# Will this change to a Trainium2 kernel pass its check?

The kernel runs 3 model parts in a row (falcon, hunyuan, whisper) on the 8 cores of one Trainium2 chip. It is written with Tile and Bass and kept as a source tree under src/, which a build step joins into one file. The check builds it, runs it in the instruction-level simulator with the race detector on, and compares the outputs with a reference. The source before the change passes.

## The change

~~~diff
--- a/src/falcon/alibi.py
+++ b/src/falcon/alibi.py
@@ -1,7 +1,10 @@
 from src.common.types import ALU, BF, F32
-from src.falcon.config import E, HEADS, T, V_W
+from src.falcon.config import E, HEADS, K_AUG, T, V_W
 def constant_rows(env, plan, temp):
     nc, g = env.nc, env.nc.gpsimd
+    g.memset(plan.k[E:K_AUG, :, :], 0.0)
+    g.memset(plan.k[E:E + 2, :, :], 1.0)
+    g.memset(plan.q[E:K_AUG, :, :], 0.0)
     slope = env.tile("f_slope", [HEADS, 1], BF, temp)
     env.stream.load(slope[:], env.ins["falcon_slope"][:].unsqueeze(1))
     pos = env.tile("f_pos", [HEADS, T], F32, temp)
@@ -17,7 +20,6 @@
     scratch = nc.dram_tensor("falcon_alibi", [HEADS, 3, T], BF)
     nc.gpsimd.dma_start(out=scratch[:, :, :], in_=parts[:])
     nc.gpsimd.dma_start(out=plan.k[E + 2:E + 5, :, :], in_=scratch[:, :, :].rearrange("h j r -> j h r"))
-    g.memset(plan.k[E:E + 2, :, :], 1.0)
     g.memset(plan.q[E:E + 5, :, :], 1.0)
     g.memset(plan.q[E:E + 2, :, :], 0.0)
     g.memset(plan.v[:, :, :, E:V_W], 1.0)
--- a/src/falcon/config.py
+++ b/src/falcon/config.py
@@ -5,7 +5,7 @@
 KD = D // 128
 MH = HID // 8 // 128
 PIECE = 32
-K_AUG = 69
+K_AUG = 128
 V_W = E + 2
 NEXT_M = 11
 
--- /dev/null
+++ b/src/falcon/fold.py
@@ -0,0 +1,38 @@
+from src.common.types import ACTF, ALU, BF, F32
+from src.falcon.config import E, HEADS, KD
+SCALE = 0.125
+class Fold:
+    def __init__(self, env, cols, bv, small):
+        self.env, self.cols, self.bv = env, cols, bv
+        self.shift = env.tile("f_ba_bf", [128, KD], BF, small)
+        self.bias = env.tile("f_qk_bias", [128, 4], F32, small)
+        self.bv_row = env.tile("f_bv_row", [1, HEADS * E], BF, small)
+        env.nc.vector.tensor_copy(self.shift[:], cols["b_a"])
+    def query_key(self, w, part_tiles, bank, scale_on):
+        env, nc = self.env, self.env.nc
+        ps = env.bank("f_fold_ps", [128, 2], F32, bank)
+        for pair in range(2):
+            for k in range(KD):
+                nc.tensor.matmul(ps[:, pair:pair + 1], part_tiles[k // 8][:, k % 8, 128 * pair:128 * pair + 128], self.shift[:, k:k + 1],
+                                 start=k == 0, stop=k == KD - 1)
+        dst = self.bias[:, 2 * w:2 * w + 2]
+        nc.vector.tensor_tensor(dst, ps[:], self.cols["b_k" if w else "b_q"], ALU.add)
+        if w == 0:
+            nc.vector.tensor_scalar_mul(dst, dst, SCALE)
+        self.gain(part_tiles, scale_on)
+    def value(self, part_tiles, bank, scale_on):
+        env, nc = self.env, self.env.nc
+        ps = env.bank("f_fold_ps", [1, HEADS * E], F32, bank)
+        for k in range(KD):
+            nc.tensor.matmul(ps[:], self.shift[:, k:k + 1], part_tiles[k // 8][:, k % 8, :], start=k == 0, stop=k == KD - 1)
+        nc.vector.tensor_tensor(self.bv_row[:], ps[:], self.bv[:], ALU.add)
+        self.gain(part_tiles, scale_on)
+    def gain(self, part_tiles, scale_on):
+        nc = self.env.nc
+        for k in range(KD):
+            w, g = part_tiles[k // 8][:, k % 8, :], self.cols["g_a"][:, k:k + 1]
+            if scale_on == "act":
+                nc.scalar.activation(w, w, ACTF.Copy, scale=g)
+            else:
+                nc.gpsimd.tensor_scalar(w, w, g, None, ALU.mult)
+
--- a/src/falcon/norm1.py
+++ b/src/falcon/norm1.py
@@ -1,7 +1,6 @@
 from src.common.norms import normalize, row_stats
 from src.common.types import BF
 from src.falcon.config import D, EPS, KD
-ON_DVE = (0, 2, 4, 6, 9, 11, 13)
 class Norm1:
     def __init__(self, env, span):
         self.env = env
@@ -12,7 +11,7 @@
         x = self.env.tile("f_xt", [128, D], BF, self.xt[i % len(self.xt)])
         self.env.nc.sync.dma_start(out=x[:], in_=self.env.ins["falcon_x"][128 * i:128 * i + 128, :])
         return x
-    def run(self, i, x, cols, h, at, banks):
+    def run(self, i, x, h, at, banks):
         env, nc = self.env, self.env.nc
         mean, inv = row_stats(env, x[:], EPS, self.st[i % 2].again(), "f_n1")
         xn = env.tile("f_xn", [128, D], BF, self.xn[i % 2])
@@ -22,8 +21,5 @@
             for j in range(8):
                 k = 8 * half + j
                 nc.tensor.transpose(ps[:, j, :], xn[:, 128 * k:128 * k + 128], env.consts.ident[:])
-            for j in range(8):
-                k = 8 * half + j
-                env.evac.affine(h[:, k, at:at + 128], ps[:, j, :], cols["g_a"][:, k:k + 1], cols["b_a"][:, k:k + 1],
-                                only="dve" if k in ON_DVE else "act")
+            nc.scalar.copy(h[:, 8 * half:8 * half + 8, at:at + 128], ps[:])
 
--- a/src/falcon/qkv.py
+++ b/src/falcon/qkv.py
@@ -1,10 +1,10 @@
 from src.common.types import ACTF, F32
 from src.common.vectors import add_row
 from src.falcon.config import E, HEADS, KD
-SCALE = 0.125
+from src.falcon.fold import SCALE
 def weight(env, w, k):
     return env.stream.take(f"f_w{w}{k // 8}")[:, k % 8, :]
-def project(env, plan, cols, bv, h, t0, n, banks):
+def project(env, plan, fold, h, t0, n, banks):
     nc, b = env.nc, 0
     for w, dst in (("q", plan.q), ("k", plan.k)):
         for pair in range(2):
@@ -14,14 +14,14 @@
                 nc.tensor.matmul(ps[:], weight(env, w, k)[:, 128 * pair:128 * pair + 128], h[:, k, :], start=k == 0, stop=k == KD - 1)
             for odd in range(2):
                 p = slice(E * odd, E * odd + E)
-                bias = cols["b_q8" if w == "q" else "b_k"][p, pair:pair + 1]
+                at = pair if w == "q" else 2 + pair
                 nc.scalar.activation(dst[0:E, 2 * pair + odd, t0:t0 + n], ps[p, :], ACTF.Identity,
-                                     bias=bias, scale=SCALE if w == "q" else 1.0)
+                                     bias=fold.bias[p, at:at + 1], scale=SCALE if w == "q" else 1.0)
     for j in range(n // 128):
         ps = env.bank("f_v_ps", [128, HEADS, E], F32, banks[b % len(banks)])
         b += 1
         flat = ps[:].rearrange("p h e -> p (h e)")
-        add_row(env, flat, bv[:], 128)
+        add_row(env, flat, fold.bv_row[:], 128)
         for k in range(KD):
             nc.tensor.matmul(flat, h[:, k, 128 * j:128 * j + 128], weight(env, "v", k), start=False, stop=k == KD - 1)
         nc.scalar.copy(plan.v[:, t0 // 128 + j, :, 0:E], ps[:])
--- a/src/falcon/stages.py
+++ b/src/falcon/stages.py
@@ -6,6 +6,7 @@
 from src.falcon.alibi import constant_rows
 from src.falcon.attend import Attend
 from src.falcon.config import D, E, HEADS, KD, MH, PIECE, T, TILES
+from src.falcon.fold import Fold
 from src.falcon.norm1 import Norm1
 from src.falcon.norm2 import Norm2
 from src.falcon.plan import Plan
@@ -21,27 +22,30 @@
         cols = self.cols = columns(env, "f_vec", [
             ("g_a", ins["falcon_g_a"], 128), ("b_a", ins["falcon_b_a"], 128), ("b_q", ins["falcon_b_q"], 128),
             ("b_k", ins["falcon_b_k"], 128), ("b_up", ins["falcon_b_up"], 128)], plan.small, span, 7)
-        cols["b_q8"] = env.tile("f_bq8", [128, 2], F32, plan.small)[:]
-        env.nc.vector.tensor_scalar_mul(cols["b_q8"], cols["b_q"], qkv.SCALE)
+        bv = row(env, "f_bv", ins["falcon_b_v"], plan.small)
         xs = [n1.fetch(0)]
-        env.stream.pump("f_wq0")
+        env.stream.pump("f_wq1")
         xs.append(n1.fetch(1))
         env.stream.pump("f_wk1")
         xs.append(n1.fetch(2))
-        bv = row(env, "f_bv", ins["falcon_b_v"], plan.small)
         env.stream.pump("f_wv1")
         xs += [n1.fetch(i) for i in range(3, 5)]
+        fold = Fold(env, cols, bv, plan.small)
+        parts = [[env.stream.take(f"f_w{w}{part}") for part in range(2)] for w in "qkv"]
+        fold.query_key(0, parts[0], 7, "act")
+        fold.query_key(1, parts[1], 7, "pool")
+        fold.value(parts[2], 7, "pool")
         constant_rows(env, plan, span.sub(10 * 1024 + 128))
         h_at = [span.take(KD * 256 * 2) for _ in range(2)]
         for g, (i0, n) in enumerate(GROUPS):
             h = env.tile("f_h", [128, KD, 128 * n], BF, h_at[g % 2])
             for i in range(i0, i0 + n):
-                n1.run(i, xs[i], cols, h, 128 * (i - i0), (0, 1))
+                n1.run(i, xs[i], h, 128 * (i - i0), (0, 1))
                 if i + 5 < TILES:
                     xs.append(n1.fetch(i + 5))
                 elif i + 5 == TILES:
                     env.stream.pump()
-            qkv.project(env, plan, cols, bv, h, 128 * i0, 128 * n, (2, 3, 4, 5, 6))
+            qkv.project(env, plan, fold, h, 128 * i0, 128 * n, (2, 3, 4, 5, 6))
         env.stream.done(*[f"f_w{w}{part}" for part in range(2) for w in "qkv"])
     def attention(self, before_mix):
         env, plan, ins = self.env, self.plan, self.env.ins
--- a/src/hunyuan/stages.py
+++ b/src/hunyuan/stages.py
@@ -90,8 +90,9 @@
         mix = env.tile("h_cmix", [OWN, HEADS, E], BF, span)
         nc.scalar.copy(xb[:], self.x1[:])
         turn_all(env, x_t, xb, OWN, 128, KD, (6, 7))
-        cross.queries(env, x_t, b_cq, self.gain["cqn"], q_t, span.sub(12 * 1024), (0, 1, 2, 3), (6, 7))
-        cross.attend(env, q_t, self.k_all, self.v_all, mix, span, (0, 2), (6, 7), (4, 5))
+        temp = span.sub(15 * 1024)
+        cross.queries(env, x_t, b_cq, self.gain["cqn"], q_t, temp.again(), (0, 1, 2, 3), (6, 7))
+        cross.attend(env, q_t, self.k_all, self.v_all, mix, temp.again(), (0, 2), (6, 7), (4, 5))
         turn_all(env, mix_t, mix[:].rearrange("p h e -> p (h e)"), OWN, 128, KD, (6, 7))
         names = [f"h_wco{k}" for k in range(KD)]
         ps = cross.dense(env, mix_t, lambda k: env.stream.take(names[k])[:, 0, :], b_co, (0, 1, 2, 3), names)
@@ -116,8 +117,9 @@
         part = Part(self.env, "h_more", MORE, self.x_more, self.gates[1], self.y_more)
         part.gather(self.h_t, NEXT, span)
         part.up(self.b_up, 2, span, banks)
+        self.env.stream.done("h_wup")
         part.down(self.b_down, CHUNKS, span, banks, sum_banks, stream)
-        self.env.stream.done("h_wup", *[f"h_wdn{m}" for m in range(0, MH, 2)])
+        self.env.stream.done(*[f"h_wdn{m}" for m in range(0, MH, 2)])
     def collect(self, stream):
         env = self.env
         self.every = env.nc.dram_tensor("hunyuan_every", [8, OWN, D], BF, addr_space="Shared")
--- a/src/schedule.py
+++ b/src/schedule.py
@@ -45,7 +45,7 @@
         hunyuan.attention(Span(falcon.plan.att.end, work.end - 12 * 1024 - falcon.plan.att.end))
         whisper = Whisper(env, Span(work.start, free.end - work.start))
         whisper.fetch(falcon.plan.att.end - 8 * 1024, tail.start)
-        spot = Span(hunyuan.work.end - 12 * 1024, 12 * 1024)
+        spot = Span(hunyuan.work.end - 23 * 1024, 23 * 1024)
         whisper.before(spot, (6, 7))
         hunyuan.cross_attention()
         hunyuan.norm3(hunyuan.work.again(), Span(falcon.plan.att.end - 8 * 1024, 8 * 1024))
--- a/src/whisper/cross_kv.py
+++ b/src/whisper/cross_kv.py
@@ -8,12 +8,13 @@
     nc, ins = env.nc, env.ins
     nc.gpsimd.memset(k_t[E:E + 2, :, :], 1.0)
     nc.gpsimd.memset(v[:], 1.0)
-    mem_at, mem_t_at = [temp.take(D * 2) for _ in range(2)], [temp.take(D * 2) for _ in range(2)]
+    mems = [env.tile("w_mem", [128, D], BF, temp) for _ in range(R_TILES // 2)]
+    for j, m in enumerate(mems):
+        env.stream.load(m[:], ins["whisper_mem"][128 * j:128 * j + 128, :])
+    mem_t_at = [temp.take(D * 2) for _ in range(2)]
     w_ck, w_cv = env.stream.take("w_wck"), env.stream.take("w_wcv")
-    for j in range(R_TILES // 2):
-        m = env.tile("w_mem", [128, D], BF, mem_at[j % 2])
+    for j, m in enumerate(mems):
         mem_t = env.tile("w_mem_t", [128, KD, 128], BF, mem_t_at[j % 2])
-        env.stream.load(m[:], ins["whisper_mem"][128 * j:128 * j + 128, :])
         turn_all(env, mem_t, m, 128, 128, KD, banks[0:1])
         ps = env.bank("w_cv_ps", [128, G], F32, banks[1])
         add_row(env, ps[:], b_cv[:], 128)
~~~

## Review

Nothing has been read yet except the change. How does src/schedule.py lay out the spans work, free, tail and spot, and in which order do the stages run?

~~~text
$ cat -n src/schedule.py | sed -n '1,61p'
1	from src.common.arena import Arena, Span
2	from src.common.consts import Consts
3	from src.common.env import Env
4	from src.common.evac import Evac
5	from src.common.exchange import Exchange
6	from src.common.owners import NEXT
7	from src.common.stream import Stream
8	from src.common.types import BF, ENG
9	from src.falcon import plan as falcon_plan
10	from src.falcon.stages import Falcon
11	from src.hunyuan import plan as hunyuan_plan
12	from src.hunyuan.config import D, OWN
13	from src.hunyuan.stages import Hunyuan
14	from src.whisper import plan as whisper_plan
15	from src.whisper.config import D as WD, T as WT
16	from src.whisper.stages import Whisper
17	SBUF = 212736
18	CONST, HAND, KEEP, RING = 2560, 5632, 27 * 1024, 62 * 1024
19	def run(tc, ins, outs):
20	    pools = tc.sbuf_pool(name="sbuf", bufs=1), tc.psum_pool(name="psum", bufs=1)
21	    with pools[0] as sbuf, pools[1] as psum, tc.manual_schedule(engines={ENG.SP}):
22	        env = Env(tc, ins, outs, Arena(sbuf, psum))
23	        span = Span(0, SBUF, "sbuf")
24	        env.consts = Consts(env, span.sub(CONST, "constants"))
25	        env.exchange, env.evac = Exchange(env), Evac(env)
26	        env.stream = Stream(env, span.sub(RING, "ring"))
27	        hand_over = span.sub(HAND, "hand-over")
28	        keep = span.sub(KEEP, "what does not depend on the layer before")
29	        work = span.sub(span.left, "work")
30	        env.stream.plan(falcon_plan.qkv_loads(ins) + falcon_plan.out_loads(ins))
31	        env.stream.plan(falcon_plan.ffn_loads(ins) + hunyuan_plan.loads(ins))
32	        env.stream.plan(whisper_plan.loads(ins))
33	        falcon, hunyuan = Falcon(env, work.again()), Hunyuan(env, keep)
34	        falcon.projections()
35	        falcon.attention(hunyuan.fetch)
36	        falcon.output()
37	        falcon.send()
38	        free = Span(falcon.plan.att.start, 16896)
39	        hunyuan.before(free.again(), (6, 7))
40	        falcon.up()
41	        falcon.down_first(hand_over.again())
42	        hunyuan.attention_input(falcon.y[0:OWN, 0:D], Span(work.end - 12 * 1024, 12 * 1024), free.again())
43	        falcon.down_later((0, 1, 2, 3), (4, 5), None)
44	        tail = Span(work.end - 8 * 1024, 8 * 1024)
45	        hunyuan.attention(Span(falcon.plan.att.end, work.end - 12 * 1024 - falcon.plan.att.end))
46	        whisper = Whisper(env, Span(work.start, free.end - work.start))
47	        whisper.fetch(falcon.plan.att.end - 8 * 1024, tail.start)
48	        spot = Span(hunyuan.work.end - 12 * 1024, 12 * 1024)
49	        whisper.before(spot, (6, 7))
50	        hunyuan.cross_attention()
51	        hunyuan.norm3(hunyuan.work.again(), Span(falcon.plan.att.end - 8 * 1024, 8 * 1024))
52	        falcon.store()
53	        parts = Span(hunyuan.work.start + 11 * 1024, 40 * 1024)
54	        hunyuan.feed_next(env.tile("h_y_next", [NEXT, D], BF, hand_over.start), parts.sub(10752), (0, 1, 2), (3, 4, 5))
55	        x = env.tile("w_x", [WT, WD], BF, hand_over.start + D * 2)
56	        env.exchange.gather(x[:], hunyuan.y_next[:, 0:WD], "R p f -> S (R p) f")
57	        hunyuan.feed_more(parts, (6, 7), (6, 7), "late")
58	        hunyuan.collect("late")
59	        late = Span(parts.end, work.end - parts.end)
60	        whisper.run(x, Span(hunyuan.keep.start, 8192 + 5760), late)
61	        hunyuan.store()
~~~

The schedule imports Stream from src/common/stream.py. How does the weight stream load, pump, take and release its tiles, and which queue carries them?

~~~text
$ cat -n src/common/stream.py | sed -n '1,64p'
1	from src.common.arena import bytes_of
2	from src.common.types import BF
3	class Load:
4	    def __init__(self, name, shape, parts):
5	        self.name, self.shape, self.parts = name, list(shape), parts
6	        self.bytes = -(-bytes_of(self.shape, BF) // 32) * 32
7	def rows(name, w, first, count, p=128):
8	    cols = w.shape[1]
9	    src = w[first:first + count * p, :].rearrange("(k p) c -> p k c", p=p)
10	    return Load(name, [p, count, cols], [(lambda t: t[:], src)])
11	def side_by_side(name, ws, chunks):
12	    widths = [w.shape[1] for w in ws]
13	    parts, at = [], 0
14	    for w, n in zip(ws, widths):
15	        parts.append((lambda t, at=at, n=n: t[:, :, at:at + n], w[:, :].rearrange("(k p) c -> p k c", p=128)))
16	        at += n
17	    return Load(name, [128, chunks, at], parts)
18	class Stream:
19	    def __init__(self, env, span):
20	        self.env, self.start, self.end = env, span.start, span.end
21	        self.queue, self.live, self.tiles, self.freed = [], [], {}, set()
22	        self.at = self.start
23	    def plan(self, loads):
24	        self.queue += loads
25	    def _room(self, size):
26	        if not self.live:
27	            return self.start if self.at + size > self.end else self.at
28	        tail = self.live[0][1]
29	        if self.at > tail:
30	            if self.at + size <= self.end:
31	                return self.at
32	            return self.start if self.start + size <= tail else None
33	        return self.at if self.at + size <= tail else None
34	    def pump(self, last=None):
35	        while self.queue and last not in self.tiles:
36	            load = self.queue[0]
37	            at = self._room(load.bytes)
38	            if at is None:
39	                return
40	            self.queue.pop(0)
41	            tile = self.env.tile(load.name, load.shape, BF, at)
42	            for dst, src in load.parts:
43	                self.load(dst(tile), src)
44	            self.live.append((load.name, at, load.bytes))
45	            self.tiles[load.name] = tile
46	            self.at = at + load.bytes
47	    def load(self, tile, src):
48	        self.env.nc.sync.dma_start(out=tile, in_=src)
49	    def side(self, load, at):
50	        tile = self.env.tile(load.name, load.shape, BF, at)
51	        for dst, src in load.parts:
52	            self.load(dst(tile), src)
53	        self.tiles[load.name] = tile
54	    def hold(self, *aps):
55	        sp = self.env.nc.sync
56	        sp.keepalive_nop([sp.lower_ap(ap) for ap in aps])
57	    def take(self, name):
58	        assert name in self.tiles, f"{name} has no room yet; ring holds {[e[0] for e in self.live]}"
59	        return self.tiles[name]
60	    def done(self, *names):
61	        self.freed |= set(names)
62	        while self.live and self.live[0][0] in self.freed:
63	            self.live.pop(0)
64	        self.pump()
~~~

src/schedule.py line 48 places spot below hunyuan.work.end, and Stream.pump places planned loads in the ring by Python order, with take asserting that a name is already loaded. How does Falcon.projections use these, and what follows constant_rows?

~~~text
$ cat -n src/falcon/stages.py | sed -n '1,80p'
1	from src.common.arena import Span
2	from src.common.owners import BLOCKS, rows_in_order
3	from src.common.types import BF, F32
4	from src.common.vectors import columns, row, spread
5	from src.falcon import ffn, mix, qkv
6	from src.falcon.alibi import constant_rows
7	from src.falcon.attend import Attend
8	from src.falcon.config import D, E, HEADS, KD, MH, PIECE, T, TILES
9	from src.falcon.norm1 import Norm1
10	from src.falcon.norm2 import Norm2
11	from src.falcon.plan import Plan
12	from src.falcon.scores import RowMax
13	GROUPS = ((0, 1), (1, 1), (2, 2), (4, 2), (6, 2))
14	class Falcon:
15	    def __init__(self, env, work):
16	        self.env, self.plan = env, Plan(env, work)
17	    def projections(self):
18	        env, plan, ins = self.env, self.plan, self.env.ins
19	        span = plan.rest.again()
20	        n1 = Norm1(env, span)
21	        cols = self.cols = columns(env, "f_vec", [
22	            ("g_a", ins["falcon_g_a"], 128), ("b_a", ins["falcon_b_a"], 128), ("b_q", ins["falcon_b_q"], 128),
23	            ("b_k", ins["falcon_b_k"], 128), ("b_up", ins["falcon_b_up"], 128)], plan.small, span, 7)
24	        cols["b_q8"] = env.tile("f_bq8", [128, 2], F32, plan.small)[:]
25	        env.nc.vector.tensor_scalar_mul(cols["b_q8"], cols["b_q"], qkv.SCALE)
26	        xs = [n1.fetch(0)]
27	        env.stream.pump("f_wq0")
28	        xs.append(n1.fetch(1))
29	        env.stream.pump("f_wk1")
30	        xs.append(n1.fetch(2))
31	        bv = row(env, "f_bv", ins["falcon_b_v"], plan.small)
32	        env.stream.pump("f_wv1")
33	        xs += [n1.fetch(i) for i in range(3, 5)]
34	        constant_rows(env, plan, span.sub(10 * 1024 + 128))
35	        h_at = [span.take(KD * 256 * 2) for _ in range(2)]
36	        for g, (i0, n) in enumerate(GROUPS):
37	            h = env.tile("f_h", [128, KD, 128 * n], BF, h_at[g % 2])
38	            for i in range(i0, i0 + n):
39	                n1.run(i, xs[i], cols, h, 128 * (i - i0), (0, 1))
40	                if i + 5 < TILES:
41	                    xs.append(n1.fetch(i + 5))
42	                elif i + 5 == TILES:
43	                    env.stream.pump()
44	            qkv.project(env, plan, cols, bv, h, 128 * i0, 128 * n, (2, 3, 4, 5, 6))
45	        env.stream.done(*[f"f_w{w}{part}" for part in range(2) for w in "qkv"])
46	    def attention(self, before_mix):
47	        env, plan, ins = self.env, self.plan, self.env.ins
48	        span = plan.rest.again()
49	        self.all_mix = env.tile("f_all_mix", [128, 2, 8, 128], BF, span)
50	        mixes = [env.tile("f_mix", [128, 8, 128], BF, span) for _ in range(2)]
51	        top, att = RowMax(env, plan, span), Attend(env, plan, span)
52	        self.own = env.tile("f_own", [128, D], BF, span)
53	        mix.fetch_own(env, ins["falcon_x"], self.own)
54	        self.gain, self.bias = spread(env, "f_gm", ins["falcon_g_m"], 128, span), spread(env, "f_bm", ins["falcon_b_m"], 128, span)
55	        self.b_o = row(env, "f_bo", ins["falcon_b_o"], plan.small)
56	        self.b_down = row(env, "f_bdn", ins["falcon_b_down"], plan.small)
57	        before_mix(Span(plan.rest.start + 48 * 1024, plan.rest.end - plan.rest.start - 48 * 1024))
58	        top.run(0, (0, 1, 2), 7)
59	        for head in range(HEADS):
60	            pair = head // 2
61	            if head + 1 < HEADS:
62	                top.run(head + 1, (0, 1, 2), 7)
63	            if head % 2 == 0:
64	                rows = env.tile("f_rows", [128, TILES, 2 * E], BF, att.rows_at[pair])
65	            att.head(head, rows, (3, 4), (5, 6))
66	            if head % 2:
67	                att.turn(rows, mixes[pair][:], 7)
68	                env.exchange.all_to_all(self.all_mix[:, pair, :, :], mixes[pair][:])
69	        env.stream.hold(self.all_mix[:, 1, :, :])
70	    def output(self):
71	        env, plan = self.env, self.plan
72	        self.x1 = env.tile("f_x1", [128, D], F32, plan.att.end - D * 4)
73	        self.norm = Norm2(env, self.own, self.x1, self.gain, self.bias, plan.small, plan.rest.start + 4096)
74	        mix.project(env, self.all_mix, self.b_o, self.norm, (0, 1, 2, 3))
75	        self.norm.finish()
76	    def send(self):
77	        env = self.env
78	        span = self.plan.rest.again()
79	        self.hid_x = env.tile("f_hidx", [128, MH, 512], BF, span)
80	        self.hid_y = env.tile("f_hidy", [128, MH, 256], BF, span)
~~~

The schedule makes falcon_plan supply the loads and falcon.plan supply the att span. Which shapes and offsets does src/falcon/plan.py give to q, k, v and att?

~~~text
$ cat -n src/falcon/plan.py | sed -n '1,24p'
1	from src.common.stream import rows
2	from src.common.types import ALL, BF
3	from src.falcon.config import HEADS, KD, MH, T, TILES, V_W
4	SPEC = {
5	    "falcon_w_q": (None, ALL), "falcon_w_k": (None, ALL), "falcon_w_v": (None, ALL),
6	    "falcon_b_q": (ALL,), "falcon_b_k": (ALL,), "falcon_b_v": (ALL,), "falcon_slope": (ALL,),
7	    "falcon_w_up": (None, ALL), "falcon_b_up": (ALL,), "falcon_w_down": (ALL, None),
8	}
9	def qkv_loads(ins):
10	    return [rows(f"f_w{w}{part}", ins[f"falcon_w_{w}"], part * 1024, 8) for w in "qkv" for part in range(2)]
11	def out_loads(ins):
12	    return [rows(f"f_wo{p}{r}", ins["falcon_w_o"], 256 * r + 128 * p, 1) for p in range(2) for r in range(8)]
13	def ffn_loads(ins):
14	    up = [rows(f"f_wup{k}", ins["falcon_w_up"], 128 * k, 4) for k in range(0, KD, 4)]
15	    return up + [rows(f"f_wdn{m}", ins["falcon_w_down"], 128 * m, 2) for m in range(0, MH, 2)]
16	class Plan:
17	    def __init__(self, env, work):
18	        self.small = work.sub(10 * 1024, "falcon small")
19	        self.att = work.sub(25088, "falcon att")
20	        self.rest = work.sub(work.left, "falcon rest")
21	        att = self.att.again()
22	        self.q = env.tile("f_q", [128, HEADS, T], BF, att)
23	        self.k = env.tile("f_k", [128, HEADS, T], BF, att)
24	        self.v = env.tile("f_v", [128, TILES, HEADS, V_W], BF, att)
~~~

The change places fold work after columns and row. How do columns, row and add_row in src/common/vectors.py place and fill their tiles?

~~~text
$ cat -n src/common/vectors.py | sed -n '1,38p'
1	from src.common.types import BF, F32
2	def columns(env, name, entries, span, temp, bank):
3	    nc = env.nc
4	    counts = [v.shape[0] // w for _, v, w in entries]
5	    total = sum(counts)
6	    assert total <= 128
7	    raw = env.tile(name + "_raw", [total, 128], BF, temp)
8	    out = env.tile(name + "_col", [128, total], F32, span)
9	    if any(w < 128 for _, _, w in entries):
10	        nc.vector.memset(raw[:], 0.0)
11	    at, views = 0, {}
12	    for (key, v, w), n in zip(entries, counts):
13	        env.stream.load(raw[at:at + n, 0:w], v[:].rearrange("(k p) -> k p", p=w))
14	        views[key] = out[:, at:at + n]
15	        at += n
16	    turned = env.bank(name + "_ps", [128, total], BF, bank)
17	    nc.tensor.transpose(turned[:], raw[:], env.consts.ident[0:total, 0:total])
18	    nc.vector.tensor_copy(out[:], turned[:])
19	    return views
20	def row(env, name, v, span):
21	    n = v.shape[0]
22	    t = env.tile(name, [1, n], BF, span)
23	    env.stream.load(t[:], v[:].unsqueeze(0))
24	    return t
25	def rows_of(env, name, vs, span):
26	    t = env.tile(name, [1, sum(v.shape[0] for v in vs)], BF, span)
27	    at = 0
28	    for v in vs:
29	        env.stream.load(t[:, at:at + v.shape[0]], v[:].unsqueeze(0))
30	        at += v.shape[0]
31	    return t
32	def spread(env, name, v, p, span):
33	    n = v.shape[0]
34	    t = env.tile(name, [p, n], BF, span)
35	    env.stream.load(t[:], v[:].unsqueeze(0).broadcast_to([p, n]))
36	    return t
37	def add_row(env, ps, bias, rows, start=True, stop=False):
38	    env.nc.tensor.matmul(ps, env.consts.ones[0:1, 0:rows], bias, start=start, stop=stop)
~~~

The change moves h_wup done ahead of part.down and widens a temporary span in cross attention. How does src/hunyuan/stages.py place and release the tiles ahead of these?

~~~text
$ cat -n src/hunyuan/stages.py | sed -n '1,80p'
1	from src.common.arena import Span
2	from src.common.norms import norm_turn
3	from src.common.owners import BLOCKS, MORE, NEXT, rows_in_order
4	from src.common.turn import turn_all
5	from src.common.types import ALU, BF, F32
6	from src.common.vectors import add_row, columns, row, rows_of
7	from src.hunyuan import cross, cross_kv, modulate, plan, qkv
8	from src.hunyuan.config import CHUNKS, D, E, EPS, HEADS, K_AUG, KD, MEM, MH, MINE, N4, OWN, ROOT, SCALE, T, TILES, V_W
9	from src.hunyuan.ffn import ALL_CHUNKS, Part
10	from src.hunyuan.self_attn import SelfAttention
11	class Hunyuan:
12	    def __init__(self, env, keep):
13	        self.env, self.small = env, keep.sub(1024)
14	        self.keep = keep.sub(keep.left)
15	    def fetch(self, temp):
16	        env, ins = self.env, self.env.ins
17	        w_mod, w_ckv = plan.loads_before(ins)
18	        env.stream.side(w_ckv, temp)
19	        self.text = cross_kv.inputs(env, temp)
20	        self.cond = modulate.inputs(env, temp)
21	        env.stream.side(w_mod, self.keep.start)
22	    def before(self, temp, banks):
23	        env, ins, keep = self.env, self.env.ins, self.keep
24	        span = temp.again()
25	        g = columns(env, "h_gain", [(n, ins[f"hunyuan_g_{n}"], E) for n in ("qn", "kn", "cqn", "ckn")], self.small, span, banks[0])
26	        for n in g:
27	            env.nc.vector.tensor_scalar_mul(g[n], g[n], ROOT * (SCALE if "q" in n else 1.0))
28	        self.gain = {n: v[0:E, :] for n, v in g.items()}
29	        self.b_up = columns(env, "h_bup", [("b", ins["hunyuan_b_up"], 128)], self.small, span, banks[0])["b"]
30	        every = modulate.compute(env, *self.cond, span, banks)
31	        self.k_all = env.tile("h_k_all", [E, 8, MINE, MEM], BF, keep)
32	        self.v_all = env.tile("h_v_all", [128, 8, 2, MINE, V_W], BF, keep)
33	        self.mod, self.gates = modulate.fetch(env, every, keep, span, banks[0])
34	        cross_kv.run(env, *self.text, self.gain["ckn"], self.k_all, self.v_all, temp.again(), banks)
35	    def attention_input(self, x, temp, span):
36	        env, ins = self.env, self.env.ins
37	        self.x = x
38	        self.rows = rows_of(env, "h_bqkv", [ins[f"hunyuan_b_{n}"] for n in "qkv"], temp), row(env, "h_bo", ins["hunyuan_b_o"], temp)
39	        mine = env.tile("h_ht", [128, KD, OWN], BF, temp)
40	        self.h = env.tile("h_hall", [128, KD, T], BF, span)
41	        norm_turn(env, mine, x, EPS, self.mod[1], self.mod[0], temp, "h_n1", (6, 7))
42	        env.exchange.gather(self.h[:].rearrange("p k (r t) -> p k r t", t=OWN), mine[:], "R p k t -> S p k R t")
43	        env.stream.hold(self.h[:])
44	    def attention(self, work):
45	        env, ins, nc, x, h = self.env, self.env.ins, self.env.nc, self.x, self.h
46	        span = work.again()
47	        bias, b_o = self.rows
48	        q, k = (env.tile(n, [128, MINE, T], BF, span) for n in ("h_q", "h_k"))
49	        v = env.tile("h_v", [128, TILES, MINE, V_W], BF, span)
50	        nc.gpsimd.memset(q[64:128, :, :], 0.0)
51	        nc.gpsimd.memset(k[64:96, :, :], 0.0)
52	        nc.gpsimd.memset(k[96:K_AUG, :, :], 1.0)
53	        nc.gpsimd.memset(v[:, :, :, E:V_W], 1.0)
54	        temps = [span.sub(4096) for _ in range(2)]
55	        mix = env.tile("h_mix", [E, 8, MINE, OWN], BF, span)
56	        all_mix = env.tile("h_all_mix", [E, 8, MINE, OWN], BF, span)
57	        att = SelfAttention(env, q, k, v, span)
58	        self.x1 = env.tile("h_x1", [OWN, D], F32, work.end - D * 4)
59	        self.work = Span(work.start, work.end - D * 4 - work.start)
60	        for i in range(TILES):
61	            qkv.project(env, i, h, bias, (self.gain["qn"], self.gain["kn"]), q, k, v, temps[i % 2].again(), (2 * (i % 2), 2 * (i % 2) + 1), (4, 5))
62	        env.stream.done("h_wqkv")
63	        for head in range(MINE):
64	            att.row_max(head, (0, 2), 6)
65	        for head in range(MINE):
66	            att.head(head, (0, 2), (4, 5))
67	            att.turn(head, mix[:, :, head, :], 7)
68	        flat = "p r h t -> p r (h t)"
69	        env.exchange.all_to_all(all_mix[:].rearrange(flat), mix[:].rearrange(flat))
70	        ps = [env.bank("h_y_ps", [OWN, N4], F32, b) for b in range(4)]
71	        for n in range(4):
72	            add_row(env, ps[n][:], b_o[:, N4 * n:N4 * n + N4], OWN)
73	        for r in range(8):
74	            w = env.stream.take(f"h_wo{r}")
75	            for i in range(MINE):
76	                for n in range(4):
77	                    nc.tensor.matmul(ps[n][:], all_mix[:, r, i, :], w[:, i, N4 * n:N4 * n + N4], start=False, stop=r == 7 and i == 1)
78	            env.stream.done(f"h_wo{r}")
79	        for n in range(4):
80	            c = slice(N4 * n, N4 * n + N4)
~~~

src/hunyuan/stages.py was cut at line 80. How does cross_attention take its tiles, and where is h_wup released?

~~~text
$ cat -n src/hunyuan/stages.py | sed -n '78,129p'
78	            env.stream.done(f"h_wo{r}")
79	        for n in range(4):
80	            c = slice(N4 * n, N4 * n + N4)
81	            nc.vector.tensor_tensor(self.x1[:, c], ps[n][:], self.gates[0][:, c], ALU.mult)
82	            nc.vector.tensor_tensor(self.x1[:, c], self.x1[:, c], x[:, c], ALU.add)
83	    def cross_attention(self):
84	        env, ins, nc = self.env, self.env.ins, self.env.nc
85	        span = self.work.again()
86	        b_cq, b_co = (row(env, f"h_b{n}", ins[f"hunyuan_b_{n}"], span) for n in ("cq", "co"))
87	        xb = env.tile("h_xb", [OWN, D], BF, span)
88	        x_t, mix_t = (env.tile(n, [128, KD, OWN], BF, span) for n in ("h_xt", "h_mixt"))
89	        q_t = env.tile("h_cq", [128, HEADS, OWN], BF, span)
90	        mix = env.tile("h_cmix", [OWN, HEADS, E], BF, span)
91	        nc.scalar.copy(xb[:], self.x1[:])
92	        turn_all(env, x_t, xb, OWN, 128, KD, (6, 7))
93	        cross.queries(env, x_t, b_cq, self.gain["cqn"], q_t, span.sub(12 * 1024), (0, 1, 2, 3), (6, 7))
94	        cross.attend(env, q_t, self.k_all, self.v_all, mix, span, (0, 2), (6, 7), (4, 5))
95	        turn_all(env, mix_t, mix[:].rearrange("p h e -> p (h e)"), OWN, 128, KD, (6, 7))
96	        names = [f"h_wco{k}" for k in range(KD)]
97	        ps = cross.dense(env, mix_t, lambda k: env.stream.take(names[k])[:, 0, :], b_co, (0, 1, 2, 3), names)
98	        for n in range(4):
99	            c = slice(N4 * n, N4 * n + N4)
100	            nc.vector.tensor_tensor(self.x1[:, c], ps[n][:], self.x1[:, c], ALU.add)
101	    def norm3(self, span, temp):
102	        env = self.env
103	        self.b_down = row(env, "h_bdn", self.env.ins["hunyuan_b_down"], span)
104	        self.h_t = env.tile("h_h3t", [128, KD, OWN], BF, span)
105	        norm_turn(env, self.h_t, self.x1[:], EPS, self.mod[4], self.mod[3], temp, "h_n3", (6, 7))
106	        self.x_more = env.tile("h_x_more", [MORE, D], F32, span)
107	        env.nc.gpsimd.dma_start(out=self.x_more[:], in_=self.x1[NEXT:OWN, :])
108	    def feed_next(self, y, span, banks, sum_banks):
109	        self.y_next = y
110	        part = Part(self.env, "h_next", NEXT, self.x1, self.gates[1], y)
111	        part.gather(self.h_t, 0, span)
112	        part.up(self.b_up, 1, span, banks)
113	        part.down(self.b_down, ALL_CHUNKS, span, banks, sum_banks)
114	    def feed_more(self, span, banks, sum_banks, stream):
115	        self.y_more = self.env.tile("h_y_more", [MORE, D], BF, span)
116	        part = Part(self.env, "h_more", MORE, self.x_more, self.gates[1], self.y_more)
117	        part.gather(self.h_t, NEXT, span)
118	        part.up(self.b_up, 2, span, banks)
119	        part.down(self.b_down, CHUNKS, span, banks, sum_banks, stream)
120	        self.env.stream.done("h_wup", *[f"h_wdn{m}" for m in range(0, MH, 2)])
121	    def collect(self, stream):
122	        env = self.env
123	        self.every = env.nc.dram_tensor("hunyuan_every", [8, OWN, D], BF, addr_space="Shared")
124	        env.exchange.run([(self.every[:, 0:NEXT, :], self.y_next[:], {"repeat": "R p f -> S R p f"}),
125	                          (self.every[:, NEXT:OWN, :], self.y_more[:], {"repeat": "R p f -> S R p f"})], stream)
126	    def store(self):
127	        for block in BLOCKS[0:2]:
128	            dst, src = rows_in_order(self.every, *block, D)(self.env.outs[1])
129	            self.env.nc.sync.dma_start(out=dst, in_=src)
~~~

The change lets cross.queries and cross.attend share temp, and src/hunyuan/cross.py is still unread. Which tiles do cross.queries and cross.attend take from the span that becomes 15 KiB?

~~~text
$ cat -n src/hunyuan/cross.py | sed -n '1,44p'
1	from src.common.norms import head_norm
2	from src.common.softmax import weigh
3	from src.common.turn import turn_all
4	from src.common.types import ACTF, ALU, AX, BF, F32
5	from src.common.vectors import add_row
6	from src.hunyuan.config import D, E, EPS, HEADS, KD, MEM, N4, OWN
7	def dense(env, x_t, weight, bias, banks, release=()):
8	    nc = env.nc
9	    ps = [env.bank("h_y_ps", [OWN, N4], F32, b) for b in banks]
10	    for n in range(4):
11	        add_row(env, ps[n][:], bias[:, N4 * n:N4 * n + N4], OWN)
12	    for k in range(KD):
13	        w = weight(k)
14	        for n in range(4):
15	            nc.tensor.matmul(ps[n][:], x_t[:, k, :], w[:, N4 * n:N4 * n + N4], start=False, stop=k == KD - 1)
16	        if release:
17	            env.stream.done(release[k])
18	    return ps
19	def queries(env, x_t, bias, gain, q_t, span, banks, turn_banks):
20	    names = [f"h_wcq{k}" for k in range(KD)]
21	    ps = dense(env, x_t, lambda k: env.stream.take(names[k])[:, 0, :], bias, banks, names)
22	    qn = env.tile("h_cqn", [OWN, HEADS, E], BF, span)
23	    head_norm(env, qn[:], [p[:] for p in ps], 4, E, EPS, span, "h_cq")
24	    turn_all(env, q_t, qn[:].rearrange("p h e -> p (h e)"), OWN, E, HEADS, turn_banks, scale=gain)
25	def attend(env, q_t, k_all, v_all, mix, span, score_banks, turn_banks, out_banks):
26	    nc = env.nc
27	    low = env.tile("h_clow", [OWN, HEADS], F32, span)
28	    p = env.tile("h_cp", [OWN, HEADS, MEM], BF, span)
29	    p_t = env.tile("h_cpt", [128, HEADS, 2, OWN], BF, span)
30	    inv = env.tile("h_cinv", [OWN, HEADS], F32, span)
31	    for g in range(HEADS // 4):
32	        ps = env.bank("h_cs_ps", [OWN, 4, MEM], F32, score_banks[g % len(score_banks)])
33	        for i in range(4):
34	            h = 4 * g + i
35	            nc.tensor.matmul(ps[:, i, :], q_t[0:E, h, :], k_all[:, h // 2, h % 2, :], start=True, stop=True)
36	        nc.vector.tensor_reduce(low[:, 4 * g:4 * g + 4], ps[:], AX.X, ALU.max, negate=True)
37	        for i in range(4):
38	            h = 4 * g + i
39	            nc.scalar.activation(p[:, h, :], ps[:, i, :], ACTF.Exp, bias=low[:, h:h + 1])
40	        flat = p[:, 4 * g:4 * g + 4, :].rearrange("p h r -> p (h r)")
41	        turn_all(env, p_t[:, 4 * g:4 * g + 4, :, :].rearrange("p h j t -> p (h j) t"), flat, OWN, 128, 8, turn_banks[g % 2:g % 2 + 1])
42	        weigh(env, lambda h: [((j, h), p_t[:, h, j, :]) for j in range(2)], lambda jh: v_all[:, jh[1] // 2, jh[0], jh[1] % 2, 0:E + 1], slice(4 * g, 4 * g + 4), E,
43	              mix[:, 4 * g:4 * g + 4, :], inv[:, 4 * g:4 * g + 4], out_banks[g % len(out_banks)])
44	    assert HEADS * E == D
~~~

Schedule line 49 passes spot to whisper.before. How much does whisper.before take from spot, and where do its other tiles lie?

~~~text
$ cat -n src/whisper/stages.py | sed -n '1,61p'
1	from src.common.norms import norm_turn
2	from src.common.types import BF, F32
3	from src.common.vectors import columns, row, rows_of
4	from src.whisper import cross, cross_kv, ffn, plan, self_attn, wide
5	from src.whisper.config import D, E, EPS, G, HEADS, K_AUG, KD, MEM, R_TILES, SCALE, T, V_W
6	class Whisper:
7	    def __init__(self, env, keep):
8	        self.env, self.keep = env, keep
9	        self.k_t = env.tile("w_ck_t", [128, HEADS, MEM], BF, keep)
10	        self.v = env.tile("w_cv", [128, R_TILES, HEADS, V_W], BF, keep)
11	    def fetch(self, k_at, v_at):
12	        for load, at in zip(plan.loads_before(self.env.ins), (k_at, v_at)):
13	            self.env.stream.side(load, at)
14	    def before(self, temp, banks):
15	        env, ins = self.env, self.env.ins
16	        vec = [(n, ins[f"whisper_{n}"], 128) for n in ("g_a", "b_a", "g_c", "b_c", "g_m", "b_m")]
17	        self.cols = columns(env, "w_vec", vec, self.keep, temp, banks[0])
18	        cb = env.ins["whisper_b_ck"]
19	        b_ck = env.tile("w_bck", [128, 3], F32, self.keep)
20	        two = columns(env, "w_bck2", [("b", cb[0:256], 128)], self.keep, temp, banks[0])["b"]
21	        one = columns(env, "w_bck1", [("b", cb[256:G], 64)], self.keep, temp, banks[0])["b"]
22	        env.nc.vector.tensor_copy(b_ck[:, 0:2], two)
23	        env.nc.vector.tensor_copy(b_ck[:, 2:3], one)
24	        cross_kv.run(env, cross_kv.inputs(env, temp), b_ck[:], self.k_t, self.v, temp, banks)
25	    def run(self, x, keep, span):
26	        env, ins, nc, cols = self.env, self.env.ins, self.env.nc, self.cols
27	        x1 = env.tile("w_x1", [T, D], F32, keep)
28	        b_cq, b_up, b_down = (row(env, f"w_b{n}", ins[f"whisper_b_{n}"], keep) for n in ("cq", "up", "down"))
29	        bias = rows_of(env, "w_bqkv", [ins[f"whisper_b_{n}"] for n in "qkv"], span)
30	        b_o, b_co = (row(env, f"w_b{n}", ins[f"whisper_b_{n}"], span) for n in ("o", "co"))
31	        q_t, k_t = (env.tile(n, [128, HEADS, T], BF, keep) for n in ("w_q", "w_k"))
32	        v = env.tile("w_v", [T, HEADS, V_W], BF, keep)
33	        mix = env.tile("w_mix", [T, HEADS, E], BF, keep)
34	        h = env.tile("w_h", [128, KD, T], BF, keep)
35	        nc.gpsimd.memset(v[:], 1.0)
36	        temp = span.sub(span.left)
37	        norm_turn(env, h, x, EPS, cols["g_a"], cols["b_a"], temp.again(), "w_n", (4, 5))
38	        ps = self_attn.project(env, h, env.stream.take("w_wqkv"), bias, 3, (0, 1, 2))
39	        env.stream.done("w_wqkv")
40	        t = temp.again()
41	        self_attn.to_rows(env, q_t, ps[0], SCALE, t, 3)
42	        self_attn.to_rows(env, k_t, ps[1], 1.0, t, 4)
43	        env.evac.copy(v[:, :, 0:E], ps[2][:].rearrange("p (h e) -> p h e", h=HEADS))
44	        self_attn.attend(env, q_t, k_t, v, mix, t, (5, 3, 4))
45	        t = temp.again()
46	        wide.project(env, "o", wide.gather_mix(env, mix, t, 4), b_o, x, x1, (0, 1, 2, 3))
47	        norm_turn(env, h, x1[:], EPS, cols["g_c"], cols["b_c"], temp.again(), "w_n", (4, 5))
48	        t = temp.again()
49	        q_t = env.tile("w_cq", [128, HEADS, T], BF, t)
50	        ps = self_attn.project(env, h, env.stream.take("w_wcq"), b_cq, 1, (0,))
51	        env.stream.done("w_wcq")
52	        self_attn.to_rows(env, q_t, ps[0], SCALE, t, 4)
53	        cross.attend(env, q_t, self.k_t, self.v, mix, t, 1, 4, (0, 4), 5)
54	        t = temp.again()
55	        wide.project(env, "co", wide.gather_mix(env, mix, t, 4), b_co, x1, x1, (0, 1, 2, 3))
56	        norm_turn(env, h, x1[:], EPS, cols["g_m"], cols["b_m"], temp.again(), "w_n", (4, 5))
57	        t = temp.again()
58	        y = env.tile("w_y", [T, D], BF, t)
59	        ffn.run(env, h, b_up, b_down, x1, y, t, (0, 1, 2, 3))
60	        env.nc.sync.dma_start(out=env.outs[2][:, :], in_=y[:])
61	        assert K_AUG == E + 2
~~~

The change hoists the w_mem loads in src/whisper/cross_kv.py into separate tiles. Which tiles does the old function take from temp, and in which order do the loads and uses come?

~~~text
$ cat -n src/whisper/cross_kv.py | sed -n '1,34p'
1	from src.common.turn import turn_all
2	from src.common.types import BF, F32
3	from src.common.vectors import add_row, row
4	from src.whisper.config import CHUNKS, D, E, G, HALF, HEADS, KD, R_TILES
5	def inputs(env, temp):
6	    return row(env, "w_bcv", env.ins["whisper_b_cv"], temp)
7	def run(env, b_cv, b_ck, k_t, v, temp, banks):
8	    nc, ins = env.nc, env.ins
9	    nc.gpsimd.memset(k_t[E:E + 2, :, :], 1.0)
10	    nc.gpsimd.memset(v[:], 1.0)
11	    mem_at, mem_t_at = [temp.take(D * 2) for _ in range(2)], [temp.take(D * 2) for _ in range(2)]
12	    w_ck, w_cv = env.stream.take("w_wck"), env.stream.take("w_wcv")
13	    for j in range(R_TILES // 2):
14	        m = env.tile("w_mem", [128, D], BF, mem_at[j % 2])
15	        mem_t = env.tile("w_mem_t", [128, KD, 128], BF, mem_t_at[j % 2])
16	        env.stream.load(m[:], ins["whisper_mem"][128 * j:128 * j + 128, :])
17	        turn_all(env, mem_t, m, 128, 128, KD, banks[0:1])
18	        ps = env.bank("w_cv_ps", [128, G], F32, banks[1])
19	        add_row(env, ps[:], b_cv[:], 128)
20	        for k in range(KD):
21	            nc.tensor.matmul(ps[:], mem_t[:, k, :], w_cv[:, k, :], start=False, stop=k == KD - 1)
22	        env.evac.copy(v[:, j, :, 0:E], ps[:].rearrange("p (h e) -> p h e", h=HEADS))
23	        cols = slice(128 * j, 128 * j + 128)
24	        for c, (at, width) in enumerate(CHUNKS):
25	            ps = env.bank("w_ck_ps", [128, 128], F32, banks[c % 2])
26	            for k in range(KD):
27	                nc.tensor.matmul(ps[0:width, :], w_ck[:, k, at:at + width], mem_t[:, k, :], start=k == 0, stop=k == KD - 1)
28	            for i in range(width // E):
29	                p = slice(E * i, E * i + E)
30	                env.evac.affine(k_t[0:E, at // E + i, cols], ps[p, :], 1.0, b_ck[p, c:c + 1])
31	    half = R_TILES // 2
32	    moves = [(k_t[0:E, i, HALF:], k_t[0:E, i, 0:HALF]) for i in range(HEADS)]
33	    moves.append((v[:, half:, :, :].rearrange("p j h e -> p (j h e)"), v[:, 0:half, :, :].rearrange("p j h e -> p (j h e)")))
34	    env.exchange.swap_pair(moves, "late")
~~~

Sizes of D, E, HEADS, KD, OWN, R_TILES and similar constants were not shown by the stage files. Which values do the config.py files and owners.py give?

~~~text
$ grep -rnE '^[A-Z_0-9, ]+ = ' src
src/hunyuan/config.py:2:T, D, HID = 768, 1408, 6144
src/hunyuan/config.py:3:OWN, TILES = OWN2, 6
src/hunyuan/config.py:4:HEADS, E = 16, 88
src/hunyuan/config.py:5:MINE = 2
src/hunyuan/config.py:6:KD, MH = D // 128, HID // 8 // 128
src/hunyuan/config.py:7:MEM, MEM_D = 256, 1024
src/hunyuan/config.py:8:KM = MEM_D // 128
src/hunyuan/config.py:9:EPS = 1e-6
src/hunyuan/config.py:10:SCALE = 0.106600358
src/hunyuan/config.py:11:ROOT = float(E) ** 0.5
src/hunyuan/config.py:12:N4 = D // 4
src/hunyuan/config.py:13:CHUNKS = ((0, 3), (3, 3), (6, 3), (9, 2))
src/hunyuan/config.py:14:K_AUG = 98
src/hunyuan/config.py:15:V_W = E + 2
src/hunyuan/modulate.py:4:WIDTH = 6 * D // 8
src/hunyuan/modulate.py:5:PART = WIDTH // 3
src/hunyuan/plan.py:4:SPEC = {
src/hunyuan/self_attn.py:4:HALF = T // 2
src/hunyuan/ffn.py:39:ALL_CHUNKS = ((0, D // 128),)
src/hunyuan/qkv.py:6:QK = 2 * MINE * E
src/whisper/config.py:1:T, D, HID = 96, 1280, 5120
src/whisper/config.py:2:HEADS, E = 5, 64
src/whisper/config.py:3:G = HEADS * E
src/whisper/config.py:4:KD, MH = D // 128, HID // 8 // 128
src/whisper/config.py:5:MEM = 1536
src/whisper/config.py:6:R_TILES = MEM // 128
src/whisper/config.py:7:HALF = MEM // 2
src/whisper/config.py:8:EPS = 1e-5
src/whisper/config.py:9:SCALE = 0.125
src/whisper/config.py:10:N4 = D // 4
src/whisper/config.py:11:CHUNKS = ((0, 128), (128, 128), (256, 64))
src/whisper/config.py:12:K_AUG = 66
src/whisper/config.py:13:V_W = E + 2
src/whisper/config.py:14:SLICE = D // 8
src/whisper/plan.py:4:SPEC = {
src/schedule.py:17:SBUF = 212736
src/schedule.py:18:CONST, HAND, KEEP, RING = 2560, 5632, 27 * 1024, 62 * 1024
src/common/owners.py:1:NEXT, MORE, REST = 12, 84, 32
src/common/owners.py:2:OWN2 = NEXT + MORE
src/common/owners.py:3:BLOCKS = ((0, NEXT, 0), (NEXT, MORE, 8 * NEXT), (OWN2, REST, 8 * OWN2))
(77 lines in all)
~~~

Sizes close the spot question: cross_attention takes 18560 bytes and then 15360 from 134656, ending at 168576, under spot at 171264; spot needs 21888 of 23552 bytes. Falcon D, KD, HEADS and T were cut out of the listing. Which values does src/falcon/config.py give, next to the K_AUG that the change raises to 128?

~~~text
$ cat -n src/falcon/config.py | sed -n '1,10p'
1	T, D, HID = 1024, 2048, 8192
2	HEADS, E = 4, 64
3	EPS = 1e-5
4	TILES = T // 128
5	KD = D // 128
6	MH = HID // 8 // 128
7	PIECE = 32
8	K_AUG = 69
9	V_W = E + 2
10	NEXT_M = 11
~~~

The config lines give KD 16, MH 8 and HEADS 4. The scale column with Copy was not read and stays open. Does the changed kernel pass the check?

## Verdict

1. The change folds the gain into the weights and the shift into the biases, widens K_AUG to 128, moves spot, hoists w_mem and releases h_wup earlier.
2. Fold: the shift matmuls read the weights before gain overwrites them, on the same tiles, so Tile orders them. The query bias becomes 0.125 * (b_a W + b_q), the right value. Each pair closes its group before the next opens in bank 7.
3. K_AUG: rows 64 to 127 of k and q are zeroed before the alibi transfer and the ones; both tiles have 128 partitions, so no row is unwritten.
4. spot: hunyuan.work is 134656 to 194816. cross_attention takes 18560 bytes, temp 15360, ending at 168576; attend needs 14464. spot starts at 171264 and needs 768 + 640 + 15360 + 5120 = 21888 of 23552 bytes.
5. SP keeps written order. The w_mem loads wait on tiles whose users are all emitted earlier, so no cycle follows.
6. h_wup: Stream._room places loads in ring order, and an earlier pump waits on matmuls already emitted.
7. Open: Copy with a column scale, and bf16 rounding of the folded weights. The rounding weighs most, and is likely within tolerance.

Forecast: passes.

## The check

~~~text
tile_stack_falcon_hunyuan_whisper.py: 44 modules, 1571 lines
Relative error of output 0 in the simulator: 4.642e-03
Relative error of output 1 in the simulator: 5.012e-03
Relative error of output 2 in the simulator: 6.512e-03
1 passed
~~~

## What the pass rests on

The check passed with relative errors of 4.642e-03, 5.012e-03 and 6.512e-03, so the two open points did not fail it. The order picked is that of the zero memset of k rows 64 to 127 before the alibi transfer into rows 66 to 68. Does output 0 go wrong when the memset comes after it?

The memset of plan.k[E:K_AUG] covers rows 64 to 127 and so includes rows 66 to 68, which the gpsimd transfer from falcon_alibi fills. Its place ahead of that transfer keeps the slope times position values. Written after the transfer, Tile orders the memset behind it, and the zeros replace the bias in every head. All rows stay initialized, and the accesses stay ordered, so the failure should be wrong values in output 0, without a race or a bad read.

~~~diff
--- a/src/falcon/alibi.py
+++ b/src/falcon/alibi.py
@@ -2,8 +2,6 @@
 from src.falcon.config import E, HEADS, K_AUG, T, V_W
 def constant_rows(env, plan, temp):
     nc, g = env.nc, env.nc.gpsimd
-    g.memset(plan.k[E:K_AUG, :, :], 0.0)
-    g.memset(plan.k[E:E + 2, :, :], 1.0)
     g.memset(plan.q[E:K_AUG, :, :], 0.0)
     slope = env.tile("f_slope", [HEADS, 1], BF, temp)
     env.stream.load(slope[:], env.ins["falcon_slope"][:].unsqueeze(1))
@@ -20,6 +18,8 @@
     scratch = nc.dram_tensor("falcon_alibi", [HEADS, 3, T], BF)
     nc.gpsimd.dma_start(out=scratch[:, :, :], in_=parts[:])
     nc.gpsimd.dma_start(out=plan.k[E + 2:E + 5, :, :], in_=scratch[:, :, :].rearrange("h j r -> j h r"))
+    g.memset(plan.k[E:K_AUG, :, :], 0.0)
+    g.memset(plan.k[E:E + 2, :, :], 1.0)
     g.memset(plan.q[E:E + 5, :, :], 1.0)
     g.memset(plan.q[E:E + 2, :, :], 0.0)
     g.memset(plan.v[:, :, :, E:V_W], 1.0)
~~~

The build and the race detector likely stay silent, and the comparison should fail on output 0 with an error clearly above 4.642e-03, since the attention has lost its alibi bias.

~~~text
tile_stack_falcon_hunyuan_whisper.py: 44 modules, 1571 lines
Relative error of output 0 in the simulator: 6.224e-01
Relative error of output 1 in the simulator: 5.974e-01
Relative error of output 2 in the simulator: 4.610e-01
E   AssertionError: relative error 6.223927e-01 > 2e-2 in output 0
E   assert 0.6223926985460848 < 0.02
1 failed
~~~

## Why

In constant_rows of src/falcon/alibi.py, the changed kernel clears rows 64 to 127 of plan.k, sets rows 64 and 65 to one, and later fills rows 66 to 68 by the gpsimd transfer from falcon_alibi. It passed with an error of 4.642e-03 in output 0. With both k memsets written after the transfer, the zeros replaced the transferred rows, and output 0 failed at 6.224e-01, above the limit of 2e-2. The runs do not isolate the Fold arithmetic, the placement of spot, the w_mem loads or the early release of h_wup.

In these runs, and in the source before the change, output 0 held where no memset written after the alibi transfer covered rows 66 to 68 of plan.k, and failed where one did.

Read before the verdict: src/schedule.py:1-61, src/common/stream.py:1-64, src/falcon/stages.py:1-80, src/falcon/plan.py:1-24, src/common/vectors.py:1-38, src/hunyuan/stages.py:1-80, src/hunyuan/stages.py:78-129, src/hunyuan/cross.py:1-44, src/whisper/stages.py:1-61, src/whisper/cross_kv.py:1-34, src/falcon/config.py:1-10.
